# Will this change to a Trainium2 kernel pass its check?

The kernel runs 3 model parts in a row (siglip, confl, internlm) on the 8 cores of one Trainium2 chip. It is written with Tile and Bass and kept as a source tree under src/, which a build step joins into one file. The check builds it, runs it in the instruction-level simulator with the race detector on, and compares the outputs with a reference. The source before the change passes.

## The change

~~~diff
--- a/src/common/attention.py
+++ b/src/common/attention.py
@@ -50,7 +50,7 @@
 def out(nc, a, s, n, i, mix, bias, dh, rows):
     nc.vector.wait_ge(s.at_v, n + i + 1)
     nc.vector.tensor_scalar(mix(i % 2, i // 4), region(a, i, dh, rows), bias(i % 2), None, ALU.add).then_inc(s.at_x, 1)
-def run(nc, a, s, n, q, k, v, mix, bias, dh, rows, hooks):
+def run(nc, a, s, n, q, k, v, mix, bias, dh, rows):
     score(nc, a, s, n, 0, q, k)
     peak(nc, a, s, n, 0)
     power(nc, a, s, n, 0)
@@ -71,5 +71,4 @@
             weigh(nc, a, s, n, i - 1, v, dh, rows)
             if (i - 1) % 4 > 1:
                 out(nc, a, s, n, i - 1, mix, bias, dh, rows)
-        hooks.get(i, lambda: None)()
 
--- a/src/common/mlp.py
+++ b/src/common/mlp.py
@@ -18,14 +18,12 @@
         hooks.get(m, lambda: None)()
 def pieces(D):
     return [(u, lo, min(512, D - lo)) for u in range(2) for lo in range(0, D, 512)]
-def down(nc, a, s, h, n, D, lhs, sizes, w, ready, loaded, both, hooks, only=range(6), later=None):
+def down(nc, a, s, h, n, D, lhs, sizes, w, ready, loaded, both, hooks, later=None):
     t, part, count = nc.tensor, a[f"part{h}"], len(pieces(D)) // 2
     t.wait_ge(*loaded)
     t.wait_ge(s.dn_act, n[1])
     t.wait_ge(s.dn_dve, n[2])
     for q, (u, lo, cols) in enumerate(pieces(D)):
-        if q not in only:
-            continue
         ps, dve = a.f32(2 + q % 2, cols), both and q % 2
         if q > 1:
             t.wait_ge(*((s.dn_dve, n[2] + q // 2) if dve else (s.dn_act, n[1] + (q // 2 if both else q - 1))))
--- a/src/confl/attn.py
+++ b/src/confl/attn.py
@@ -9,10 +9,9 @@
     k = lambda hd: a["kT"][rows(hd), 0, :]
     v = lambda c, hd: a["V"][:, c, hd * DH : hd * DH + DH]
     mix = lambda hd, h: a["mixT"][rows(hd), 0, h * 256 : h * 256 + 256]
-    piece = lambda q: lambda: project(nc, a, s, stream, 0, outs, pieces, True, range(2 * q, 2 * q + 2))
-    attention.run(nc, a, s, n, q, k, v, mix, lambda hd: 0.0, DH, 64, {5: piece(0), 6: piece(1)})
-    project(nc, a, s, stream, 1, outs, tuple(x + y for x, y in zip(pieces, (4, 2, 2))), False)
-def project(nc, a, s, stream, h, outs, pieces, both, only=range(4)):
-    lhs = lambda m, u: a["mixT"][:, 0, h * 256 + u * 128 : h * 256 + u * 128 + 128]
-    mlp.down(nc, a, s, h, pieces, D, lhs, [128], a["cw_o"], [(s.at_x, outs + 2 * h + 2)], stream.at(plan.WO), both, {}, only)
+    attention.run(nc, a, s, n, q, k, v, mix, lambda hd: 0.0, DH, 64)
+    for h in range(2):
+        lhs = lambda m, u: a["mixT"][:, 0, h * 256 + u * 128 : h * 256 + u * 128 + 128]
+        before = tuple(x + h * y for x, y in zip(pieces, (4, 2, 2)))
+        mlp.down(nc, a, s, h, before, D, lhs, [128], a["cw_o"], [(s.at_x, outs + 2 * h + 2)], stream.at(plan.WO), True, {})
 
--- a/src/confl/qkv.py
+++ b/src/confl/qkv.py
@@ -6,7 +6,7 @@
 ALU = mybir.AluOpType
 ACT = mybir.ActivationFunctionType
 ACC, SWAP, VT = (0, 1, 4), (7, 2), 3
-def project(nc, a, s, stream, h, arrived, copies, vec, hook=lambda: None):
+def project(nc, a, s, stream, h, arrived, copies, vec, hooks={}):
     t, v, hall, w = nc.tensor, nc.vector, a[f"hall{h}"], a["cw_qkv"]
     cols = slice(h * 256, h * 256 + 256)
     t.wait_ge(s.gat[h], ARRIVE * arrived)
@@ -17,8 +17,7 @@
         for c in range(K):
             x = t.matmul(a.f32(ACC[i], 256), w[:, i, c, :], tokens.half(hall, c), start=c == 0, stop=c == K - 1)
         x.then_inc(s.rot_pe, 1)
-        if i == 1:
-            hook()
+        hooks.get(i, lambda: None)()
         if i < 2:
             v.wait_ge(s.rot_pe, 6 * h + i + 1)
             raw = a["qraw"] if i == 0 else a["kraw"]
--- a/src/internlm/keys.py
+++ b/src/internlm/keys.py
@@ -2,7 +2,7 @@
 GROUP = 8
 def chunk(nc, a, s, stream, c, banks):
     t = nc.tensor
-    t.wait_ge(*stream.at(plan.KEYS + c))
+    t.wait_ge(*stream.at(plan.KEYS + c + c // 4))
     for i in range(2):
         ps, n = a.b16(banks[i]), 2 * c + i
         if n > 1:
--- a/src/internlm/mix.py
+++ b/src/internlm/mix.py
@@ -10,7 +10,7 @@
     for b in range(B):
         part, c = divmod(b, plan.VB)
         if c == 0:
-            t.wait_ge(*stream.at(plan.VALS + part))
+            t.wait_ge(*stream.at(plan.VALS[part]))
         x = t.matmul(out[:, b, :], a[f"v{part}"][:, c, :], a["iPT"][:, b, :], start=False, stop=b == B - 1, skip_group_check=True)
     x.then_inc(s.il_pe, 1)
     nc.vector.wait_ge(s.il_pe, 7)
--- a/src/internlm/plan.py
+++ b/src/internlm/plan.py
@@ -1,7 +1,7 @@
 KEYS = 42
-W = KEYS + 8
+W = KEYS + 9
 WO, ICOS, ISIN = range(W + 6, W + 9)
-VALS = W + 9
+VALS = (KEYS + 4, W + 11, W + 9, W + 10)
 KB, VB = 16, 32
 def vectors(vec, ins):
     for t in range(2):
@@ -9,11 +9,10 @@
 def keys(nc, a, stream, ins, chunks):
     src = ins["internlm_k_past"].rearrange("b k s e -> s (b k) e")
     for c in chunks:
-        stream.load(nc.sync, KEYS + c, a["kTc"][:, KB * c : KB * c + KB, :], src[:, KB * c : KB * c + KB, :])
-def values(nc, a, stream, ins):
+        stream.load(nc.sync, KEYS + c + c // 4, a["kTc"][:, KB * c : KB * c + KB, :], src[:, KB * c : KB * c + KB, :])
+def values(nc, a, stream, ins, c):
     src = ins["internlm_v_past"].rearrange("b k s e -> s (b k) e")
-    for c in range(4):
-        stream.load(nc.sync, VALS + c, a[f"v{c}"][:, :, :], src[:, VB * c : VB * c + VB, :])
+    stream.load(nc.sync, VALS[c], a[f"v{c}"][:, :, :], src[:, VB * c : VB * c + VB, :])
 def weights(nc, a, stream, ins):
     lo, i = 0, W
     for n in ("w_q", "w_k", "w_v"):
--- a/src/schedule.py
+++ b/src/schedule.py
@@ -41,6 +41,8 @@
     nc.tensor.wait_ge(s.col_act, 1)
     vectors.columns(nc, a, vs, a["rowS"], ps, loaded, s.vec_pe, slice(18, None))
 def later_loads(nc, a, s, stream, ins):
+    nc.sync.wait_ge(s.v_pe, 4)
+    iplan.values(nc, a, stream, ins, 0)
     nc.sync.wait_ge(s.vec_pe, 3)
     for h in range(2):
         nc.sync.wait_ge(s.gat[h], 16)
@@ -49,9 +51,11 @@
     nc.sync.wait_ge(s.gat[1], 48)
     iplan.weights(nc, a, stream, ins)
     iplan.last(nc, a, stream, ins)
+    iplan.values(nc, a, stream, ins, 2)
+    iplan.values(nc, a, stream, ins, 3)
     nc.sync.wait_ge(s.dn_pe, 40)
-    nc.sync.wait_ge(s.gat[1], 64)
-    iplan.values(nc, a, stream, ins)
+    nc.sync.wait_ge(s.conv, 16)
+    iplan.values(nc, a, stream, ins, 1)
 def blocks(nc, a, s, stream, vs, vc, vt, full):
     S, C = (lambda n: a["vecS"][:, vs.col[n] :]), (lambda n: a["vecC"][:, vc.col[n] :])
     C1 = lambda n: C(n)[:, 0:1]
@@ -89,31 +93,30 @@
     table(nc, a, ACT.Silu, 1)
     tables.turn(nc, a, s)
     up1 = lambda h, hooks: ff.up(nc, a, s, stream, h, "f1", 10 + 4 * h, 2, C("b_f1up"), cplan.F1UP, hooks)
-    down1 = lambda h, hooks: ff.down(nc, a, s, stream, h, "f1", 10 + 4 * h, (24 + 4 * h, 21 + 4 * h, 3), cplan.F1DOWN, hooks)
-    up1(0, {0: lambda: take(1), 1: lambda: go(1, 1, 0)})
+    down1 = lambda h, hooks: ff.down(nc, a, s, stream, h, "f1", 10 + 4 * h, (24 + 4 * h, 18 + 4 * h, 6), cplan.F1DOWN, hooks)
+    up1(0, {2: lambda: take(1), 3: lambda: go(1, 1, 0)})
     down1(0, {0: lambda: out(1, 1)})
     nc.tensor.wait_ge(s.tab_dve, 3)
     key(0)
     up1(1, {1: lambda: got(0, 2, "b_f1down", 0.5), 2: lambda: go(0, 2, 1), 3: lambda: out(0, 2)})
     down1(1, {})
-    cqkv.project(nc, a, s, stream, 0, 3, (29, 3), C1, lambda: got(1, 2, "b_f1down", 0.5))
-    go(1, 2, 1)
+    cqkv.project(nc, a, s, stream, 0, 3, (26, 6), C1, {1: lambda: got(1, 2, "b_f1down", 0.5), 2: lambda: go(1, 2, 1)})
     out(1, 2)
     cqkv.rotate(nc, a, s, 0)
-    cqkv.project(nc, a, s, stream, 1, 3, (29, 3), C1)
+    cqkv.project(nc, a, s, stream, 1, 3, (26, 6), C1)
     table(nc, a, ACT.Exp, 2)
     cqkv.rotate(nc, a, s, 1)
     for h in range(2):
         outputs.send(nc, s, full[0], a[f"y0_{h}"][:, :], h, s.yout0)
-    attn.run(nc, a, s, stream, 8, 4, (32, 29, 3))
+    attn.run(nc, a, s, stream, 8, 4, (32, 26, 6))
     table(nc, a, ACT.Sigmoid, 3)
     for h in range(2):
         got(h, 3, "b_o", 1.0)
         go(h, 3, 2)
         out(h, 3)
     key(1)
-    nc.tensor.wait_ge(s.dn_act, 35)
-    nc.tensor.wait_ge(s.dn_dve, 5)
+    nc.tensor.wait_ge(s.dn_act, 30)
+    nc.tensor.wait_ge(s.dn_dve, 10)
     conv.glu(nc, a, s, stream, 0, 4, C1)
     key(2)
     conv.glu(nc, a, s, stream, 1, 4, C1)
@@ -127,17 +130,17 @@
     conv.norm(nc, a, s, C1)
     nc.tensor.wait_ge(s.kt_act, 10)
     for j, h in enumerate((1, 0)):
-        conv.project(nc, a, s, stream, h, (40 + 4 * j, 35 + 2 * j, 5 + 2 * j), {})
+        conv.project(nc, a, s, stream, h, (40 + 4 * j, 30 + 2 * j, 10 + 2 * j), {})
     nc.tensor.wait_ge(s.cv_dve, 4)
-    key(5)
-    got(1, 4, "b_pw2", 1.0)
-    go(1, 4, 3)
-    out(1, 4)
-    for c in range(6, 8):
+    for h in (1, 0):
+        got(h, 4, "b_pw2", 1.0)
+        go(h, 4, 3)
+        out(h, 4)
+    for c in range(5, 8):
         key(c)
     up2 = lambda j, h, hooks: ff.up(nc, a, s, stream, h, "f2", 18 + 4 * j, 5, C("b_f2up"), cplan.F2UP, hooks)
-    down2 = lambda j, h, hooks, later=None: ff.down(nc, a, s, stream, h, "f2", 18 + 4 * j, (48 + 4 * j, 39 + 4 * j, 9), cplan.F2DOWN, hooks, later)
-    up2(0, 1, {0: lambda: got(0, 4, "b_pw2", 1.0), 1: lambda: go(0, 4, 3), 3: lambda: out(0, 4)})
+    down2 = lambda j, h, hooks, later=None: ff.down(nc, a, s, stream, h, "f2", 18 + 4 * j, (48 + 4 * j, 34 + 4 * j, 14), cplan.F2DOWN, hooks, later)
+    up2(0, 1, {})
     down2(0, 1, {})
     up2(1, 0, {3: lambda: got(1, 5, "b_f2down", 0.5)})
     def last_norm():
@@ -178,7 +181,7 @@
         prologue(nc, a, s, stream, ins, vs, vc, vt)
         later_loads(nc, a, s, stream, ins)
         blocks(nc, a, s, stream, vs, vc, vt, full)
-        for sem, n in ((s.gat[1], 96), (s.y_dve, 3), (s.yout0, 16 * 8), (s.il_dve, 1), (s.dn_act, 47), (s.dn_dve, 9), (s.up_act, 26), *(stream.at(iplan.ISIN + c) for c in range(5))):
+        for sem, n in ((s.gat[1], 96), (s.y_dve, 3), (s.yout0, 16 * 8), (s.il_dve, 1), (s.dn_act, 42), (s.dn_dve, 14), (s.up_act, 26), *(stream.at(iplan.ISIN + c) for c in range(4))):
             nc.sync.wait_ge(sem, n)
         nc.sync.nop().then_inc(s.fin, 1)
     outputs.store(nc.sync, outs[0], full[0])
--- a/src/siglip/layer.py
+++ b/src/siglip/layer.py
@@ -41,13 +41,13 @@
     vectors.spread(nc, a, (4, 7), a["brow"][:, 2:4, :], a["normS"], (stream.at(plan.GM), stream.at(plan.BM)), (s.tab_pe, 0), (s.tab_act, 0))
     nc.tensor.wait_ge(s.tab_act, 2)
     nc.vector.wait_ge(s.tab_act, 2)
-    piece = lambda q: lambda: project(nc, a, s, stream, 0, True, range(2 * q, 2 * q + 2))
-    attention.run(nc, a, s, 0, q, k, v, mix, bias, DH, 0, {5: piece(0), 6: piece(1), 7: piece(2)})
-    project(nc, a, s, stream, 1, False)
-def project(nc, a, s, stream, h, both, only=range(6)):
+    attention.run(nc, a, s, 0, q, k, v, mix, bias, DH, 0)
+    for h in range(2):
+        project(nc, a, s, stream, h)
+def project(nc, a, s, stream, h):
     lhs = lambda m, u: a["mixT"][0:DH, m, h * 256 + u * 128 : h * 256 + u * 128 + 128]
     ready = [(s.at_x, 2 * h + 1), (s.at_x, 2 * h + 2)]
-    mlp.down(nc, a, s, h, (6 * h, 3 * h, 3 * h), D, lhs, [DH, DH], a["sw_o"], ready, stream.at(plan.WO), both, {}, only)
+    mlp.down(nc, a, s, h, (6 * h, 3 * h, 3 * h), D, lhs, [DH, DH], a["sw_o"], ready, stream.at(plan.WO), True, {})
 def settle(nc, a, s, h):
     own.average(nc, a, s, h, 0)
     own.normalize(nc, a, s, h, 0, W, EPS, a["normS"][:, 0, :], a["normS"][:, 1, :])
@@ -59,7 +59,7 @@
     lhs = lambda m, u: a[f"hid{h}"][0 : FF[m], m, u * 128 : u * 128 + 128]
     ready = [(s.up_act, 5 * h + m + 1) for m in range(5)]
     nc.tensor.wait_ge(*stream.at(plan.DOWN_T))
-    mlp.down(nc, a, s, h, (12 + 6 * h, 9 + 6 * h, 3), D, lhs, FF, a["sw_down"], ready, stream.at(plan.DOWN), False, hooks)
+    mlp.down(nc, a, s, h, (12 + 6 * h, 6 + 6 * h, 6), D, lhs, FF, a["sw_down"], ready, stream.at(plan.DOWN), False, hooks)
 def collect(nc, a, s, stream, h):
     own.total(nc, a, s, h, 0, W, a["brow"][:, 0, 0:W], stream.at(plan.BO))
     own.update(nc, a, s, h, 0, W)
~~~

## Review

The change moves loads of v0, v2 and v3 earlier and reorders projections. Which files make up src/, and where may the memory placement be set?

~~~text
$ wc -l src/*
    1 src/NAME
  206 src/build.py
   27 src/common/arena.py
   74 src/common/attention.py
   24 src/common/consts.py
    8 src/common/exchange.py
   50 src/common/mlp.py
   12 src/common/outputs.py
   52 src/common/own.py
   47 src/common/plan.py
   21 src/common/rsqrt.py
   17 src/common/sems.py
   13 src/common/split.py
   10 src/common/stream.py
    4 src/common/tokens.py
   51 src/common/vectors.py
    6 src/common/warm.py
   17 src/confl/attn.py
   30 src/confl/chain.py
    5 src/confl/config.py
   65 src/confl/conv.py
   11 src/confl/ff.py
   38 src/confl/plan.py
   48 src/confl/qkv.py
   37 src/confl/tables.py
    3 src/internlm/config.py
   14 src/internlm/keys.py
   44 src/internlm/mix.py
   29 src/internlm/plan.py
   60 src/internlm/qkv.py
   49 src/internlm/scores.py
   29 src/internlm/spread.py
    6 src/main.py
  199 src/schedule.py
    4 src/siglip/config.py
   54 src/siglip/entry.py
   65 src/siglip/layer.py
   28 src/siglip/plan.py
   65 src/siglip/qkv.py
 1523 total
~~~

The listing gave the files of src/, with src/common/plan.py and src/common/arena.py as places where memory may be set. Which offsets does src/common/plan.py state for the tiles v0 to v3?

~~~text
$ cat -n src/common/plan.py | sed -n '1,47p'
1	from concourse import mybir
2	BF, F = mybir.dt.bfloat16, mybir.dt.float32
3	SLAB = 208896
4	def chain(o, end, *items):
5	    out = {}
6	    for name, shape, dtype in items:
7	        n = 4 if dtype == F else 2
8	        for s in shape[1:]:
9	            n *= s
10	        out[name] = (o, shape, dtype)
11	        o += -(-n // 32) * 32
12	    assert o <= end, (items[0][0], o, end)
13	    return out
14	def tables():
15	    yield chain(0, 2176, ("ident", [128, 128], BF), ("sel", [128, 2, 32], BF), ("gsum", [128, 128], F), ("selg", [4, 128], BF), ("perm", [128, 128], BF),
16	                ("fold", [128, 32], F), ("ident32", [128, 128], F), ("junk", [128, 8], F))
17	    yield chain(2176, 11072, ("biasA", [128, 9], BF), ("gainA", [128, 9], F), ("colC", [128, 96], BF), ("vecS", [128, 64], F), ("vecC", [128, 96], F), ("taps", [128, 15], F),
18	                ("brow", [4, 8, 288], BF), ("qkvb", [128, 6], F))
19	    yield chain(11072, 22528, ("xown", [128, 2, 288], F), ("xn0", [128, 288], BF), ("xn1", [128, 288], BF), ("tmp0", [128, 288], F), ("tmp1", [128, 288], F),
20	                ("normO", [128, 2, 256], BF), ("hsend0", [128, 288], BF), ("hsend1", [128, 288], BF), ("st", [128, 2, 6], F),
21	                ("mv", [128, 2, 2], F), ("tot", [128, 2, 4], F), ("nw", [128, 2, 2, 4], F), ("y0_0", [128, 288], BF), ("y0_1", [128, 288], BF), ("y1_0", [128, 256], BF), ("y1_1", [128, 256], BF), ("y2", [128, 256], BF))
22	    yield chain(22528, 55296, ("hall0", [128, 8, 288], BF), ("hall1", [128, 8, 288], BF), ("part0", [128, 2, 1152], BF), ("part1", [128, 2, 1152], BF),
23	                ("recv0", [128, 2, 1152], BF), ("recv1", [128, 2, 1152], BF), ("hid0", [128, 5, 256], BF), ("hid1", [128, 5, 256], BF))
24	    yield chain(22528, 50176, ("h1", [128, 9, 512], BF), ("xnat", [128, 4, 1152], BF), ("xn1_0", [128, 1152], BF), ("xn1_1", [128, 1152], BF),
25	                ("st1", [128, 4, 3, 6], F), ("mv1", [128, 4, 2], F), ("nx1", [128, 2, 2], F), ("nw1", [128, 2, 2, 2], F), ("x64", [64, 1152], BF))
26	    yield chain(50176, 55296, ("y2all", [128, 8, 256], BF))
27	    yield chain(55296, 67776, ("qT", [128, 2, 512], BF), ("kT", [128, 2, 512], BF), ("V", [128, 4, 144], BF), ("P", [128, 3, 512], BF),
28	                ("PT", [128, 2, 512], BF), ("mixT", [128, 2, 512], BF), ("sm", [128, 4, 4], F))
29	    yield chain(67776, 86272, ("cs", [128, 2, 4, 32], BF), ("cexp", [128, 8, 128], BF), ("cosT", [128, 512], BF), ("sinT", [128, 512], BF), ("swap", [128, 128], BF),
30	                ("diag", [128, 15, 128], BF), ("uT", [128, 526], BF), ("qraw", [128, 512], BF), ("kraw", [128, 512], BF), ("vraw", [128, 2, 256], BF), ("rt", [128, 2, 256], F),
31	                ("sig", [128, 2, 256], F), ("cst", [128, 4, 6], F), ("cmv", [128, 4, 2], F), ("csq", [128, 2, 4], F), ("ctot", [128, 2, 4], F), ("cstall", [128, 8, 8], F), ("cn", [128, 4, 128], BF))
32	    yield chain(67776, 86272, ("hI", [128, 8, 128], BF), ("it1", [128, 384], F), ("it2", [128, 384], F), ("rot", [128, 384], F), ("vN", [128, 128], BF),
33	                ("snew", [128, 2], F), ("qb", [128, 256], BF), ("qI", [128, 128, 2], BF), ("sT", [128, 256], F), ("im", [128, 4], F), ("isum", [128, 8], F),
34	                ("iP", [128, 2, 128], F), ("iPb", [128, 2, 128], BF), ("idiag", [128, 2, 128], BF), ("iPT", [128, 128, 2], BF), ("mixI", [128, 256], BF))
35	    yield chain(77536, 86272, ("rowL", [4, 10, 256], BF))
36	    yield chain(94880, 128480, ("sw_qkv", [128, 3, 9, 144], BF), ("sw_o", [72, 2, 1152], BF), ("sw_up", [128, 9, 538], BF), ("sw_down", [128, 5, 1152], BF))
37	    yield chain(94464, 102656, ("v0", [128, 32, 128], BF))
38	    yield chain(144864, 153056, ("v1", [128, 32, 128], BF))
39	    yield chain(102656, 110848, ("iw_o", [128, 2, 2048], BF))
40	    yield chain(112096, 128480, ("v2", [128, 32, 128], BF), ("v3", [128, 32, 128], BF))
41	    yield chain(128480, 175584, ("cw_f1up", [128, 8, 512], BF), ("cw_f1down", [128, 4, 1024], BF), ("cw_qkv", [128, 3, 8, 128], BF), ("cw_o", [128, 1, 1024], BF),
42	                ("cw_pw1", [128, 2, 8, 128], BF), ("cw_pw2", [128, 1, 1024], BF), ("cw_f2up", [128, 8, 512], BF), ("cw_f2down", [128, 4, 1024], BF))
43	    yield chain(128480, 144864, ("iw_qkv", [128, 16, 512], BF))
44	    yield chain(175584, SLAB, ("kTc", [128, 128, 128], BF), ("ics", [128, 2, 64], BF))
45	    yield chain(55296, 67776, ("rowS", [1, 5632], BF))
46	    yield chain(191968, 208352, ("rowT", [1, 1920], BF), ("sg_qkv", [128, 3, 9, 144], BF))
47	    yield chain(86272, 94464, ("normS", [128, 2, 288], BF), ("normL", [128, 8, 256], BF))
~~~

src/schedule.py, at 199 lines, holds the order of the blocks. What order and waits does src/schedule.py state in its first 80 lines?

~~~text
$ cat -n src/schedule.py | sed -n '1,80p'
1	from concourse import mybir
2	from src.common import consts, outputs, own, plan, vectors
3	from src.common.arena import Arena
4	from src.common.sems import Sems
5	from src.common.stream import Stream
6	from src.common.warm import table, warm
7	from src.confl import attn, chain, conv, ff, tables
8	from src.confl import plan as cplan
9	from src.confl import qkv as cqkv
10	from src.internlm import keys, mix, scores, spread
11	from src.internlm import plan as iplan
12	from src.internlm import qkv as iqkv
13	from src.siglip import entry
14	from src.siglip import layer as siglip
15	from src.siglip import plan as splan
16	ACT = mybir.ActivationFunctionType
17	BF = mybir.dt.bfloat16
18	TAIL = "junk hI it1 it2 rot vN snew qb qI sT im isum iP iPb idiag iPT hall1 ident ident32 ics iw_qkv kTc xown recv0 sel selg brow st mv tot nw tmp0 normO gsum y1_0 y1_1"
19	LAST = "vN idiag iPT v0 v1 v2 v3 mixI iw_o part0 recv0 perm y1_1 sel y2 y2all"
20	LATER = "y2 y2all mixI y1_0 hI it1 it2 rot vN snew qb qI sT im isum iP iPb idiag iPT".split()
21	def prologue(nc, a, s, stream, ins, vs, vc, vt):
22	    splan.vectors(vs, ins)
23	    vectors.load(nc.scalar, vs, a["rowS"], s.vec_in)
24	    splan.load(nc, a, stream, ins)
25	    consts.make(nc, a, s)
26	    splan.load_rest(nc, a, stream, ins)
27	    pid = nc.sync.partition_id()
28	    cplan.load(nc, a, stream, ins, pid)
29	    cplan.vectors(vc, vt, ins, pid)
30	    iplan.vectors(vc, ins)
31	    vectors.load(nc.sync, vt, a["rowT"], s.vec_in3)
32	    vectors.load_columns(nc.sync, vc, a["colC"], s.vec_in2)
33	    iplan.keys(nc, a, stream, ins, range(4))
34	    nc.tensor.wait_ge(s.con_dve, 1)
35	    ps, loaded = a.f32(7, vs.w), (s.vec_in, 16 * len(vs.loads))
36	    vectors.columns(nc, a, vs, a["rowS"], ps, loaded, s.vec_pe, slice(0, 18))
37	    nc.scalar.wait_ge(s.vec_pe, 1)
38	    nc.scalar.copy(a["biasA"][:, :], ps[:, 0:9])
39	    nc.scalar.copy(a["gainA"][:, :], ps[:, 9:18]).then_inc(s.col_act, 1)
40	    entry.residual_load(nc, a, s, ins, nc.gpsimd.partition_id())
41	    nc.tensor.wait_ge(s.col_act, 1)
42	    vectors.columns(nc, a, vs, a["rowS"], ps, loaded, s.vec_pe, slice(18, None))
43	def later_loads(nc, a, s, stream, ins):
44	    nc.sync.wait_ge(s.vec_pe, 3)
45	    for h in range(2):
46	        nc.sync.wait_ge(s.gat[h], 16)
47	        nc.sync.wait_ge(s.up_pe, 5 * h + 1)
48	        iplan.keys(nc, a, stream, ins, range(4 + 2 * h, 6 + 2 * h))
49	    nc.sync.wait_ge(s.gat[1], 48)
50	    iplan.weights(nc, a, stream, ins)
51	    iplan.last(nc, a, stream, ins)
52	    nc.sync.wait_ge(s.dn_pe, 40)
53	    nc.sync.wait_ge(s.gat[1], 64)
54	    iplan.values(nc, a, stream, ins)
55	def blocks(nc, a, s, stream, vs, vc, vt, full):
56	    S, C = (lambda n: a["vecS"][:, vs.col[n] :]), (lambda n: a["vecC"][:, vc.col[n] :])
57	    C1 = lambda n: C(n)[:, 0:1]
58	    key = lambda c: keys.chunk(nc, a, s, stream, c, (4, 7))
59	    got = lambda h, k, row, factor: chain.collect(nc, a, s, h, k, cplan.ROW[row][1], factor, stream.at(cplan.ROW[row][0]))
60	    take = lambda h: chain.handover(nc, a, s, h, 1, 288, stream.at(splan.BD))
61	    go = lambda h, k, n: chain.settle(nc, a, s, h, k, n)
62	    out = lambda h, k: own.launch(nc, a, s, h, k, 256)
63	    def finish():
64	        vectors.keep(nc, a.f32(7, vs.w), a["vecS"][:, 0 : vs.w], (s.vec_pe, 2), s.vec_dve)
65	        for eng in (nc.scalar, nc.vector, nc.tensor):
66	            eng.wait_ge(s.vec_dve, 1)
67	    siglip.start(nc, a, s, stream, S("b_q"), finish)
68	    siglip.mixes(nc, a, s, stream)
69	    table(nc, a, ACT.Gelu_apprx_tanh, 0)
70	    for h in range(2):
71	        siglip.collect(nc, a, s, stream, h)
72	        siglip.settle(nc, a, s, h)
73	        own.launch(nc, a, s, h, 0, 288)
74	    nc.tensor.wait_ge(s.at_x, 4)
75	    tables.norms(nc, a, s, stream)
76	    nc.vector.wait_ge(s.tab_act, 7)
77	    nc.tensor.wait_ge(s.tab_act, 7)
78	    up_bias = a["vecS"][:, vs.col["b_up"] : vs.col["b_up"] + 4], S("b_up_t")
79	    siglip.up(nc, a, s, stream, 0, up_bias, {})
80	    vectors.columns(nc, a, vt, a["rowT"], a.f32(4, 15), (s.vec_in3, 16), s.vec_pe)
~~~

What order and waits does src/schedule.py state in lines 81 to 160?

~~~text
$ cat -n src/schedule.py | sed -n '81,160p'
81	    vectors.keep(nc, a.f32(4, 15), a["taps"][:, :], (s.vec_pe, 3), s.vec_dve)
82	    vectors.keep(nc, a["colC"][:, 0 : vc.w], a["vecC"][:, 0 : vc.w], (s.vec_in2, 16 * len(vc.loads)), s.vec_dve)
83	    for eng in (nc.scalar, nc.vector):
84	        eng.wait_ge(s.vec_dve, 3)
85	    tables.expand(nc, a, s, stream, a["taps"])
86	    siglip.down(nc, a, s, stream, 0, {})
87	    siglip.up(nc, a, s, stream, 1, up_bias, {2: lambda: take(0), 4: lambda: go(0, 1, 0)})
88	    siglip.down(nc, a, s, stream, 1, {1: lambda: out(0, 1)})
89	    table(nc, a, ACT.Silu, 1)
90	    tables.turn(nc, a, s)
91	    up1 = lambda h, hooks: ff.up(nc, a, s, stream, h, "f1", 10 + 4 * h, 2, C("b_f1up"), cplan.F1UP, hooks)
92	    down1 = lambda h, hooks: ff.down(nc, a, s, stream, h, "f1", 10 + 4 * h, (24 + 4 * h, 21 + 4 * h, 3), cplan.F1DOWN, hooks)
93	    up1(0, {0: lambda: take(1), 1: lambda: go(1, 1, 0)})
94	    down1(0, {0: lambda: out(1, 1)})
95	    nc.tensor.wait_ge(s.tab_dve, 3)
96	    key(0)
97	    up1(1, {1: lambda: got(0, 2, "b_f1down", 0.5), 2: lambda: go(0, 2, 1), 3: lambda: out(0, 2)})
98	    down1(1, {})
99	    cqkv.project(nc, a, s, stream, 0, 3, (29, 3), C1, lambda: got(1, 2, "b_f1down", 0.5))
100	    go(1, 2, 1)
101	    out(1, 2)
102	    cqkv.rotate(nc, a, s, 0)
103	    cqkv.project(nc, a, s, stream, 1, 3, (29, 3), C1)
104	    table(nc, a, ACT.Exp, 2)
105	    cqkv.rotate(nc, a, s, 1)
106	    for h in range(2):
107	        outputs.send(nc, s, full[0], a[f"y0_{h}"][:, :], h, s.yout0)
108	    attn.run(nc, a, s, stream, 8, 4, (32, 29, 3))
109	    table(nc, a, ACT.Sigmoid, 3)
110	    for h in range(2):
111	        got(h, 3, "b_o", 1.0)
112	        go(h, 3, 2)
113	        out(h, 3)
114	    key(1)
115	    nc.tensor.wait_ge(s.dn_act, 35)
116	    nc.tensor.wait_ge(s.dn_dve, 5)
117	    conv.glu(nc, a, s, stream, 0, 4, C1)
118	    key(2)
119	    conv.glu(nc, a, s, stream, 1, 4, C1)
120	    table(nc, a, ACT.Silu, 4)
121	    nc.tensor.wait_ge(s.kt_act, 6)
122	    iqkv.fold(nc, a, s, stream, C("ilm_g0"), 0)
123	    conv.taps(nc, a, s)
124	    iqkv.fold(nc, a, s, stream, C("ilm_g1"), 1)
125	    for c in (3, 4):
126	        keys.chunk(nc, a, s, stream, c, (2, 3))
127	    conv.norm(nc, a, s, C1)
128	    nc.tensor.wait_ge(s.kt_act, 10)
129	    for j, h in enumerate((1, 0)):
130	        conv.project(nc, a, s, stream, h, (40 + 4 * j, 35 + 2 * j, 5 + 2 * j), {})
131	    nc.tensor.wait_ge(s.cv_dve, 4)
132	    key(5)
133	    got(1, 4, "b_pw2", 1.0)
134	    go(1, 4, 3)
135	    out(1, 4)
136	    for c in range(6, 8):
137	        key(c)
138	    up2 = lambda j, h, hooks: ff.up(nc, a, s, stream, h, "f2", 18 + 4 * j, 5, C("b_f2up"), cplan.F2UP, hooks)
139	    down2 = lambda j, h, hooks, later=None: ff.down(nc, a, s, stream, h, "f2", 18 + 4 * j, (48 + 4 * j, 39 + 4 * j, 9), cplan.F2DOWN, hooks, later)
140	    up2(0, 1, {0: lambda: got(0, 4, "b_pw2", 1.0), 1: lambda: go(0, 4, 3), 3: lambda: out(0, 4)})
141	    down2(0, 1, {})
142	    up2(1, 0, {3: lambda: got(1, 5, "b_f2down", 0.5)})
143	    def last_norm():
144	        own.average(nc, a, s, 1, 5)
145	        chain.final(nc, a, s, 1, 5)
146	        spread.square(nc, a, s)
147	    def last_spread():
148	        spread.average(nc, a, s, 11)
149	        spread.normalize(nc, a, s)
150	    rest = []
151	    down2(1, 0, {0: last_norm, 2: last_spread}, rest)
152	    spread.launch(nc, a, s)
153	    nc.gpsimd.wait_ge(s.gat[1], 96)
154	    for send in rest:
155	        send()
156	def tail(nc, a, s, stream, full):
157	    got = lambda: chain.collect(nc, a, s, 0, 5, cplan.ROW["b_f2down"][1], 0.5, stream.at(cplan.B_F2))
158	    outputs.send(nc, s, full[1], a["y1_1"][:, :], 1, s.yout1)
159	    iqkv.project(nc, a, s, 6, got)
160	    table(nc, a, ACT.Exp, 5)
~~~

The iplan loads at src/schedule.py lines 33 to 54 pass indices to stream.load. How does src/common/stream.py turn an index into a semaphore and a count?

~~~text
$ cat -n src/common/stream.py | sed -n '1,10p'
1	RING = 16
2	class Stream:
3	    def __init__(self, tc):
4	        self.ring = [tc.alloc_semaphore(f"load{i}") for i in range(RING)]
5	    def at(self, i):
6	        return self.ring[i % RING], 16 * (i // RING + 1)
7	    def load(self, eng, i, out, in_):
8	        if i >= RING:
9	            eng.wait_ge(self.ring[i % RING], 16 * (i // RING))
10	        eng.dma_start(out=out, in_=in_).then_inc(self.ring[i % RING], 16)
~~~

The new plan of the values uses KEYS + 4 and W + 9 to W + 11 as indices. What does src/internlm/plan.py load, in which order and under which indices, before the change?

~~~text
$ cat -n src/internlm/plan.py | sed -n '1,29p'
1	KEYS = 42
2	W = KEYS + 8
3	WO, ICOS, ISIN = range(W + 6, W + 9)
4	VALS = W + 9
5	KB, VB = 16, 32
6	def vectors(vec, ins):
7	    for t in range(2):
8	        vec.add(f"ilm_g{t}", ins["internlm_g_a"][1024 * t : 1024 * t + 1024], 8)
9	def keys(nc, a, stream, ins, chunks):
10	    src = ins["internlm_k_past"].rearrange("b k s e -> s (b k) e")
11	    for c in chunks:
12	        stream.load(nc.sync, KEYS + c, a["kTc"][:, KB * c : KB * c + KB, :], src[:, KB * c : KB * c + KB, :])
13	def values(nc, a, stream, ins):
14	    src = ins["internlm_v_past"].rearrange("b k s e -> s (b k) e")
15	    for c in range(4):
16	        stream.load(nc.sync, VALS + c, a[f"v{c}"][:, :, :], src[:, VB * c : VB * c + VB, :])
17	def weights(nc, a, stream, ins):
18	    lo, i = 0, W
19	    for n in ("w_q", "w_k", "w_v"):
20	        w = ins[f"internlm_{n}"]
21	        for t in range(2):
22	            out = a["iw_qkv"][:, 8 * t : 8 * t + 8, lo : lo + w.shape[1]]
23	            stream.load(nc.sync, i, out, w[1024 * t : 1024 * t + 1024, :].rearrange("(p c) n -> p c n", c=8))
24	            i += 1
25	        lo += w.shape[1]
26	def last(nc, a, stream, ins):
27	    stream.load(nc.sync, WO, a["iw_o"][:, :, :], ins["internlm_w_o"].rearrange("(g p) n -> p g n", p=128))
28	    for i, n in ((ICOS, "cos"), (ISIN, "sin")):
29	        stream.load(nc.sync, i, a["ics"][:, i - ICOS, :], ins[f"internlm_{n}"].broadcast_to([128, 64]))
~~~

The first wait of the changed later_loads is v_pe at 4, and the bytes of v0 overlap sw_qkv. Who increments v_pe in src/siglip/qkv.py, and which reads of sw_qkv stand before it?

~~~text
$ cat -n src/siglip/qkv.py | sed -n '1,65p'
1	from concourse import mybir
2	from src.siglip import plan
3	from src.siglip.config import DH, HEADS, K, QKV, SCALE
4	ALU = mybir.AluOpType
5	ACT = mybir.ActivationFunctionType
6	BANKS = (4, 7, 5, 6)
7	def fold(nc, a, s, stream):
8	    t, w, ps, bias = nc.tensor, a["sw_qkv"], a.f32(0, 6), a["biasA"]
9	    t.wait_ge(s.col_act, 1)
10	    for i in range(3):
11	        t.wait_ge(*stream.at(plan.WQ + i))
12	        for hd in range(HEADS):
13	            out = ps[0:DH, 2 * i + hd : 2 * i + hd + 1]
14	            for c in range(K):
15	                x = t.matmul(out, w[:, i, c, hd * DH : hd * DH + DH], bias[:, c : c + 1], start=c == 0, stop=c == K - 1, skip_group_check=True)
16	    x.then_inc(s.fold_pe, 1)
17	def scale(nc, a, s, stream, i):
18	    nc.vector.wait_ge(s.col_act, 1)
19	    nc.vector.wait_ge(*stream.at(plan.WQ + i))
20	    gain = a["gainA"][:, :].unsqueeze(2).broadcast_to([128, K, QKV])
21	    nc.vector.tensor_tensor(a["sg_qkv"][:, i, :, :], a["sw_qkv"][:, i, :, :], gain, ALU.mult).then_inc(s.fold_w, 1)
22	def scale_k(nc, a, s, stream):
23	    nc.scalar.wait_ge(s.col_act, 1)
24	    nc.scalar.wait_ge(*stream.at(plan.WK))
25	    for c in range(K):
26	        x = nc.scalar.activation(a["sg_qkv"][:, 1, c, :], a["sw_qkv"][:, 1, c, :], ACT.Copy, scale=a["gainA"][:, c : c + 1])
27	    x.then_inc(s.fold_k, 1)
28	def biases(nc, a, s, rows):
29	    nc.vector.wait_ge(s.fold_pe, 1)
30	    nc.vector.tensor_tensor(a["qkvb"][0:DH, :], a.f32(0, 6)[0:DH, :], rows[0:DH, 0:6], ALU.add).then_inc(s.fold_dve, 1)
31	def keys(nc, a, s, h):
32	    t, h1, w = nc.tensor, a["h1"], a["sg_qkv"]
33	    t.wait_ge(s.n1_act, 2 * h + 2)
34	    t.wait_ge(s.n1_evd, 2 * h + 2)
35	    for g in range(4):
36	        i, hd = g // 2, g % 2
37	        t.wait_ge(*((s.fold_w, 1), (s.fold_k, 1))[i])
38	        ps = a.f32(BANKS[g])[0:DH, h * 256 : h * 256 + 256]
39	        for c in range(K):
40	            x = t.matmul(ps, w[:, i, c, hd * DH : hd * DH + DH], h1[:, c, h * 256 : h * 256 + 256], start=c == 0, stop=c == K - 1, skip_group_check=True)
41	        x.then_inc(s.qk_pe, 1)
42	def keep(nc, a, s):
43	    nc.vector.wait_ge(s.fold_dve, 1)
44	    for g in range(4):
45	        i, hd = g // 2, g % 2
46	        ps, b = a.f32(BANKS[g])[0:DH, :], a["qkvb"][0:DH, g : g + 1]
47	        if i:
48	            nc.scalar.wait_ge(s.fold_dve, 1)
49	            nc.scalar.wait_ge(s.qk_pe, 5 + g)
50	            nc.scalar.activation(a["kT"][0:DH, hd, :], ps, ACT.Identity, bias=b).then_inc(s.qk_act, 1)
51	        else:
52	            nc.vector.wait_ge(s.qk_pe, 5 + g)
53	            nc.vector.tensor_scalar(a["qT"][0:DH, hd, :], ps, b, SCALE, ALU.add, ALU.mult).then_inc(s.qk_dve, 1)
54	def values(nc, a, s):
55	    t, h1, w = nc.tensor, a["h1"], a["sg_qkv"]
56	    t.wait_ge(s.fold_w, 2)
57	    t.wait_ge(s.fold_dve, 1)
58	    for u in range(4):
59	        ps = a.f32(u, QKV)
60	        for c in range(K):
61	            x = t.matmul(ps, h1[:, c, u * 128 : u * 128 + 128], w[:, 2, c, :], start=c == 0, stop=c == K - 1)
62	        x.then_inc(s.v_pe, 1)
63	        eng, sem = ((nc.scalar, s.v_act), (nc.vector, s.v_dve))[u % 2]
64	        eng.wait_ge(s.v_pe, u + 1)
65	        (eng.tensor_copy if u % 2 else eng.copy)(a["V"][:, u, 0:QKV], ps).then_inc(sem, 1)
~~~

The change drops the only argument of mlp.down and passes both as true for both halves of the projections after attention, where half 1 had false. How does src/common/mlp.py count dn_pe, dn_act and dn_dve and place the pieces before the change?

~~~text
$ cat -n src/common/mlp.py | sed -n '1,50p'
1	from concourse import mybir
2	from src.common import exchange, tokens
3	from src.common.exchange import ARRIVE
4	ACT = mybir.ActivationFunctionType
5	def up(nc, a, s, h, n, K, w, sizes, func, bias, arrived, loaded, hooks):
6	    t, hall, hid = nc.tensor, a[f"hall{h}"], a[f"hid{h}"]
7	    t.wait_ge(s.gat[h], ARRIVE * arrived)
8	    t.wait_ge(*loaded)
9	    for m, rows in enumerate(sizes):
10	        ps = a.f32((n + m) % 2, 256)
11	        if n + m > 1:
12	            t.wait_ge(s.up_act, n + m - 1)
13	        for c in range(K):
14	            i = t.matmul(ps[0:rows, :], w(c, m), tokens.half(hall, c), start=c == 0, stop=c == K - 1)
15	        i.then_inc(s.up_pe, 1)
16	        nc.scalar.wait_ge(s.up_pe, n + m + 1)
17	        nc.scalar.activation(hid[0:rows, m, :], ps[0:rows, :], func, bias=bias(m)[0:rows, 0:1]).then_inc(s.up_act, 1)
18	        hooks.get(m, lambda: None)()
19	def pieces(D):
20	    return [(u, lo, min(512, D - lo)) for u in range(2) for lo in range(0, D, 512)]
21	def down(nc, a, s, h, n, D, lhs, sizes, w, ready, loaded, both, hooks, only=range(6), later=None):
22	    t, part, count = nc.tensor, a[f"part{h}"], len(pieces(D)) // 2
23	    t.wait_ge(*loaded)
24	    t.wait_ge(s.dn_act, n[1])
25	    t.wait_ge(s.dn_dve, n[2])
26	    for q, (u, lo, cols) in enumerate(pieces(D)):
27	        if q not in only:
28	            continue
29	        ps, dve = a.f32(2 + q % 2, cols), both and q % 2
30	        if q > 1:
31	            t.wait_ge(*((s.dn_dve, n[2] + q // 2) if dve else (s.dn_act, n[1] + (q // 2 if both else q - 1))))
32	        for m, rows in enumerate(sizes):
33	            if q == 0 or (u == 1 and lo == 0):
34	                t.wait_ge(*ready[m] if q == 0 else ready[-1])
35	            i = t.matmul(ps, lhs(m, u), w[0:rows, m, lo : lo + cols], start=m == 0, stop=m == len(sizes) - 1)
36	        i.then_inc(s.dn_pe, 1)
37	        eng = nc.vector if dve else nc.scalar
38	        eng.wait_ge(s.dn_pe, n[0] + q + 1)
39	        out = part[:, u, lo : lo + cols]
40	        (eng.tensor_copy(out, ps) if dve else eng.copy(out, ps)).then_inc(s.dn_dve if dve else s.dn_act, 1)
41	        hooks.get(q, lambda: None)()
42	        if q % count == count - 1:
43	            u and hooks.get("last", lambda: None)()
44	            copies = n[1] + (q // 2 if both else q) + 1, n[2] + ((q + 1) // 2 if both else 0)
45	            send = lambda u=u, copies=copies: scatter(nc, a, s, h, u, D, copies)
46	            send() if later is None else later.append(send)
47	def scatter(nc, a, s, h, u, D, copies):
48	    nc.gpsimd.wait_ge(s.dn_act, copies[0])
49	    nc.gpsimd.wait_ge(s.dn_dve, copies[1])
50	    exchange.scatter(nc, s, a[f"recv{h}"][:, u : u + 1, 0:D], a[f"part{h}"][:, u : u + 1, 0:D], s.sct[h][u])
~~~

src/siglip/qkv.py lines 8 to 26 read sw_qkv on the tensor, vector and scalar engines, and line 62 increments v_pe after waits on fold_w and fold_dve. Which ops of src/common/own.py do the moved out hooks run, and on which engine?

~~~text
$ cat -n src/common/own.py | sed -n '1,52p'
1	from concourse import mybir
2	from src.common import exchange
3	from src.common.exchange import ARRIVE
4	from src.common.rsqrt import rsqrt
5	ALU = mybir.AluOpType
6	BANK = 5
7	def total(nc, a, s, h, k, W, bias, *loaded):
8	    t, ps, recv, sel = nc.tensor, a.f32(BANK + h, W), a[f"recv{h}"], a["sel"]
9	    t.wait_ge(s.own_dve[h], 2 * k)
10	    for load in loaded:
11	        t.wait_ge(*load)
12	    t.matmul(ps[:, :], a["selg"][:, :], bias, start=True, stop=False, skip_group_check=True)
13	    for u in range(2):
14	        t.wait_ge(s.sct[h][u], ARRIVE * (k + 1))
15	        for g in range(4):
16	            i = t.matmul(ps[32 * g : 32 * g + 32, :], sel[:, u, :], recv[:, u, g * W : g * W + W], start=False, stop=u == 1, skip_group_check=True)
17	    i.then_inc(s.own_pe[h], 1)
18	def update(nc, a, s, h, k, W, factor=1.0):
19	    v, x = nc.vector, a["xown"][:, h, 0:W]
20	    v.wait_ge(s.own_pe[h], 2 * k + 1)
21	    v.scalar_tensor_tensor(x, a.f32(BANK + h, W), factor, x, ALU.mult, ALU.add)
22	    v.drain()
23	    rows(nc, a, s, h, W)
24	def rows(nc, a, s, h, W):
25	    v, st, mv = nc.vector, a["st"][:, h, :], a["mv"][:, h, :]
26	    v.bn_stats(st, a["xown"][:, h, 0:W])
27	    v.drain()
28	    v.bn_aggr(mv, st)
29	    v.drain()
30	    v.scalar_tensor_tensor(mv[:, 1:2], mv[:, 0:1], mv[:, 0:1], mv[:, 1:2], ALU.mult, ALU.add).then_inc(s.own_dve[h], 1)
31	def average(nc, a, s, h, k):
32	    nc.tensor.wait_ge(s.own_dve[h], 2 * k + 1)
33	    nc.tensor.matmul(a.f32(BANK + h, 2), a["gsum"][:, :], a["mv"][:, h, :], start=True, stop=True).then_inc(s.own_pe[h], 1)
34	def moments(nc, a, s, h, k, eps):
35	    v, ps, tot = nc.vector, a.f32(BANK + h, 2), a["tot"][:, h, :]
36	    v.wait_ge(s.own_pe[h], 2 * k + 2)
37	    v.tensor_scalar(tot[:, 1:2], ps[:, 1:2], eps, None, ALU.add)
38	    v.drain()
39	    v.scalar_tensor_tensor(tot[:, 2:3], ps[:, 0:1], ps[:, 0:1], tot[:, 1:2], ALU.mult, ALU.subtract)
40	    return ps[:, 0:1], rsqrt(v, tot[:, 2:3], a["nw"][:, h, :, 0:1])
41	def normalize(nc, a, s, h, k, W, eps, gain, bias):
42	    v, xn, tmp, K = nc.vector, a[f"xn{h}"][:, 0:W], a[f"tmp{h}"][:, 0:W], W // 32
43	    mean, r = moments(nc, a, s, h, k, eps)
44	    v.scalar_tensor_tensor(tmp, a["xown"][:, h, 0:W], mean, gain, ALU.subtract, ALU.mult)
45	    v.drain()
46	    v.scalar_tensor_tensor(xn, tmp, r, bias, ALU.mult, ALU.add)
47	    v.drain()
48	    v.transpose(a[f"hsend{h}"][:, 0:W].rearrange("p (c t) -> p c t", c=K), xn.rearrange("p (q c) -> p c q", c=K)).then_inc(s.own_dve[h], 1)
49	def launch(nc, a, s, h, k, W):
50	    nc.gpsimd.wait_ge(s.own_dve[h], 2 * k + 2)
51	    exchange.gather(nc, s, a[f"hall{h}"][:, :, 0:W], a[f"hsend{h}"][:, 0:W], s.gat[h])
52	    nc.gpsimd.wait_ge(s.gat[h], ARRIVE * (k + 1))
~~~

The wait before the load of v1 changes from gat[1] at 64 to conv at 16. How does src/confl/conv.py use conv and the banks?

~~~text
$ cat -n src/confl/conv.py | sed -n '1,65p'
1	from concourse import mybir
2	from src.common import exchange, mlp, tokens
3	from src.common.exchange import ARRIVE
4	from src.common.rsqrt import rsqrt
5	from src.confl import plan
6	from src.confl.config import D, EPS, K, TAPS
7	ALU = mybir.AluOpType
8	ACT = mybir.ActivationFunctionType
9	AX = mybir.AxisListType
10	GLU = ((0, 1), (2, 3))
11	CV = (4, 7, 0, 1)
12	def glu(nc, a, s, stream, h, arrived, vec):
13	    t, hall, w = nc.tensor, a[f"hall{h}"], a["cw_pw1"]
14	    t.wait_ge(s.gat[h], ARRIVE * arrived)
15	    for i in (1, 0):
16	        t.wait_ge(*stream.at(plan.PW1U + i))
17	        for c in range(K):
18	            x = t.matmul(a.f32(GLU[h][i], 256), w[:, i, c, :], tokens.half(hall, c), start=c == 0, stop=c == K - 1)
19	        x.then_inc(s.glu_pe, 1)
20	    nc.scalar.wait_ge(s.glu_pe, 2 * h + 1)
21	    nc.scalar.activation(a["sig"][:, h, :], a.f32(GLU[h][1], 256), ACT.Sigmoid, bias=vec("b_gate")).then_inc(s.glu_act, 1)
22	    nc.vector.wait_ge(s.glu_act, h + 1)
23	    nc.vector.wait_ge(s.glu_pe, 2 * h + 2)
24	    nc.vector.scalar_tensor_tensor(a["uT"][:, 7 + 256 * h : 263 + 256 * h], a.f32(GLU[h][0], 256), vec("b_u"), a["sig"][:, h, :], ALU.add, ALU.mult).then_inc(s.glu_dve, 1)
25	def taps(nc, a, s):
26	    p, v = nc.tensor, nc.vector
27	    for t in range(4):
28	        p.wait_ge(s.glu_dve, 2 if t else 1)
29	        for j in range(TAPS):
30	            x = p.matmul(a.f32(CV[t], 128), a["uT"][:, t * 128 + j : t * 128 + j + 128], a["diag"][:, j, :], start=j == 0, stop=j == TAPS - 1)
31	        x.then_inc(s.cv_pe, 1)
32	        v.wait_ge(s.cv_pe, t + 1)
33	        v.bn_stats(a["cst"][:, t, :], a.f32(CV[t], 128))
34	        v.drain()
35	        v.bn_aggr(a["cmv"][:, t, :], a["cst"][:, t, :])
36	    mv, sq = a["cmv"], a["csq"][:, 0, :]
37	    v.drain()
38	    v.tensor_tensor(sq, mv[:, :, 0], mv[:, :, 0], ALU.mult)
39	    v.drain()
40	    v.tensor_tensor(mv[:, :, 1], mv[:, :, 1], sq, ALU.add).then_inc(s.cst_dve, 1)
41	    nc.gpsimd.wait_ge(s.cst_dve, 1)
42	    exchange.gather(nc, s, a["cstall"][:, :, :], mv[:, :, :].rearrange("p t z -> p (t z)"), s.conv)
43	def norm(nc, a, s, vec):
44	    v, tot, sq = nc.vector, a["ctot"], a["csq"][:, 0, :]
45	    v.wait_ge(s.conv, ARRIVE)
46	    v.tensor_reduce(tot[:, :, :], a["cstall"][:, :, :].rearrange("p r (t z) -> p z t r", z=2), AX.X, ALU.add)
47	    v.drain()
48	    v.tensor_scalar(tot[:, :, :], tot[:, :, :], 0.125, None, ALU.mult)
49	    v.drain()
50	    v.tensor_tensor(sq, tot[:, 0, :], tot[:, 0, :], ALU.mult)
51	    v.drain()
52	    v.scalar_tensor_tensor(tot[:, 1, :], sq, EPS, tot[:, 1, :], ALU.subtract, ALU.subtract)
53	    rs = rsqrt(v, tot[:, 1, :], a["csq"])
54	    v.drain()
55	    for t in range(4):
56	        h = t // 2
57	        v.tensor_scalar(a["cn"][:, t, :], a.f32(CV[t], 128), tot[:, 0, t : t + 1], rs[:, t : t + 1], ALU.subtract, ALU.mult).then_inc(s.cv_dve, 1)
58	        nc.tensor.wait_ge(s.cv_dve, t + 1)
59	        nc.tensor.transpose(a.b16(5 + h, 256)[:, (t % 2) * 128 : (t % 2) * 128 + 128], a["cn"][:, t, :], a["ident"][:, :]).then_inc(s.cv_tr, 1)
60	        if t % 2:
61	            nc.scalar.wait_ge(s.cv_tr, t + 1)
62	            nc.scalar.activation(a["mixT"][:, 0, h * 256 : h * 256 + 256], a.b16(5 + h, 256), ACT.Silu, bias=vec("b_dw"), scale=vec("g_dw")).then_inc(s.cv_act, 1)
63	def project(nc, a, s, stream, h, pieces, hooks):
64	    lhs = lambda m, u: a["mixT"][:, 0, h * 256 + u * 128 : h * 256 + u * 128 + 128]
65	    mlp.down(nc, a, s, h, pieces, D, lhs, [128], a["cw_pw2"], [(s.cv_act, h + 1)], stream.at(plan.PW2), True, hooks)
~~~

src/siglip/qkv.py showed v_pe at line 62, but not the order of fold, scale, keys and values on each engine. In which order does src/siglip/layer.py issue them, and what follows?

~~~text
$ cat -n src/siglip/layer.py | sed -n '1,65p'
1	from concourse import mybir
2	from src.common import attention, exchange, mlp, own, vectors
3	from src.siglip import entry, plan, qkv
4	from src.siglip.config import D, DH, EPS, FF, K, W
5	ACT = mybir.ActivationFunctionType
6	def start(nc, a, s, stream, rows, finish):
7	    for pair in range(2):
8	        for j in range(2):
9	            entry.statistics(nc, a, 2 * pair + j, stream.at(plan.X0 + 2 * pair + j))
10	        entry.normalize(nc, a, s, pair)
11	        if pair == 0:
12	            qkv.scale(nc, a, s, stream, 0)
13	        for j in range(2):
14	            entry.turn(nc, a, s, 2 * pair + j)
15	            entry.keep(nc, a, s, 2 * pair + j)
16	        if pair == 0:
17	            qkv.scale_k(nc, a, s, stream)
18	            finish()
19	        else:
20	            qkv.scale(nc, a, s, stream, 2)
21	        qkv.keys(nc, a, s, pair)
22	    qkv.fold(nc, a, s, stream)
23	    qkv.biases(nc, a, s, rows)
24	    qkv.keep(nc, a, s)
25	    qkv.values(nc, a, s)
26	    entry.residual(nc, a, s)
27	def mixes(nc, a, s, stream):
28	    q = lambda hd, t: a["qT"][0:DH, hd, t * 128 : t * 128 + 128]
29	    k = lambda hd: a["kT"][0:DH, hd, :]
30	    v = lambda c, hd: a["V"][:, c, hd * DH : hd * DH + DH]
31	    mix = lambda hd, h: a["mixT"][0:DH, hd, h * 256 : h * 256 + 256]
32	    bias = lambda hd: a["qkvb"][0:DH, 4 + hd : 5 + hd]
33	    for sem in (s.qk_dve, s.qk_act, s.v_act, s.v_dve):
34	        nc.tensor.wait_ge(sem, 2)
35	    nc.gpsimd.wait_ge(s.v_pe, 4)
36	    nc.gpsimd.wait_ge(s.res_pe, 2)
37	    exchange.credit(nc, s, s.free, *(a[n][:] for n in ("recv0", "recv1", "hall0", "hall1")))
38	    nc.gpsimd.wait_ge(s.free, exchange.ARRIVE)
39	    nc.vector.wait_ge(s.res_act, 2)
40	    nc.tensor.wait_ge(s.res_act, 2)
41	    vectors.spread(nc, a, (4, 7), a["brow"][:, 2:4, :], a["normS"], (stream.at(plan.GM), stream.at(plan.BM)), (s.tab_pe, 0), (s.tab_act, 0))
42	    nc.tensor.wait_ge(s.tab_act, 2)
43	    nc.vector.wait_ge(s.tab_act, 2)
44	    piece = lambda q: lambda: project(nc, a, s, stream, 0, True, range(2 * q, 2 * q + 2))
45	    attention.run(nc, a, s, 0, q, k, v, mix, bias, DH, 0, {5: piece(0), 6: piece(1), 7: piece(2)})
46	    project(nc, a, s, stream, 1, False)
47	def project(nc, a, s, stream, h, both, only=range(6)):
48	    lhs = lambda m, u: a["mixT"][0:DH, m, h * 256 + u * 128 : h * 256 + u * 128 + 128]
49	    ready = [(s.at_x, 2 * h + 1), (s.at_x, 2 * h + 2)]
50	    mlp.down(nc, a, s, h, (6 * h, 3 * h, 3 * h), D, lhs, [DH, DH], a["sw_o"], ready, stream.at(plan.WO), both, {}, only)
51	def settle(nc, a, s, h):
52	    own.average(nc, a, s, h, 0)
53	    own.normalize(nc, a, s, h, 0, W, EPS, a["normS"][:, 0, :], a["normS"][:, 1, :])
54	def up(nc, a, s, stream, h, bias, hooks):
55	    cols = a["sw_up"][:, :, 0:512].rearrange("p c (q m) -> p c m q", m=4)
56	    w = lambda c, m: cols[:, c, m, :] if m < 4 else a["sw_up"][:, c, 512:538]
57	    mlp.up(nc, a, s, h, 5 * h, K, w, FF, ACT.Gelu_apprx_tanh, lambda m: bias[0][:, m : m + 1] if m < 4 else bias[1][:, 0:1], 1, stream.at(plan.UP), hooks)
58	def down(nc, a, s, stream, h, hooks):
59	    lhs = lambda m, u: a[f"hid{h}"][0 : FF[m], m, u * 128 : u * 128 + 128]
60	    ready = [(s.up_act, 5 * h + m + 1) for m in range(5)]
61	    nc.tensor.wait_ge(*stream.at(plan.DOWN_T))
62	    mlp.down(nc, a, s, h, (12 + 6 * h, 9 + 6 * h, 3), D, lhs, FF, a["sw_down"], ready, stream.at(plan.DOWN), False, hooks)
63	def collect(nc, a, s, stream, h):
64	    own.total(nc, a, s, h, 0, W, a["brow"][:, 0, 0:W], stream.at(plan.BO))
65	    own.update(nc, a, s, h, 0, W)
~~~

src/siglip/layer.py lines 11 to 25 put scale, scale_k, keys and fold ahead of values. The tiles that share bytes with v0 to v3 are sw_qkv, sw_up, sw_down, cw_qkv and cw_o in src/common/plan.py. Which lines of src/ name one of these tiles?

~~~text
$ grep -rnE 'sw_qkv|sw_up|sw_down|sw_o|cw_qkv|cw_o\b|cw_\{|\[f"v\{' src
src/internlm/mix.py:14:        x = t.matmul(out[:, b, :], a[f"v{part}"][:, c, :], a["iPT"][:, b, :], start=False, stop=b == B - 1, skip_group_check=True)
src/internlm/plan.py:16:        stream.load(nc.sync, VALS + c, a[f"v{c}"][:, :, :], src[:, VB * c : VB * c + VB, :])
src/common/plan.py:36:    yield chain(94880, 128480, ("sw_qkv", [128, 3, 9, 144], BF), ("sw_o", [72, 2, 1152], BF), ("sw_up", [128, 9, 538], BF), ("sw_down", [128, 5, 1152], BF))
src/common/plan.py:41:    yield chain(128480, 175584, ("cw_f1up", [128, 8, 512], BF), ("cw_f1down", [128, 4, 1024], BF), ("cw_qkv", [128, 3, 8, 128], BF), ("cw_o", [128, 1, 1024], BF),
src/confl/ff.py:6:    cols = a[f"cw_{f}up"][:, :, :].rearrange("p c (q m) -> p c m q", m=len(FF))
src/confl/ff.py:11:    mlp.down(nc, a, s, h, pieces, D, lhs, FF, a[f"cw_{f}down"], ready, stream.at(load), False, hooks, later=later)
src/confl/attn.py:17:    mlp.down(nc, a, s, h, pieces, D, lhs, [128], a["cw_o"], [(s.at_x, outs + 2 * h + 2)], stream.at(plan.WO), both, {}, only)
src/confl/plan.py:23:        put(WQ + i, a["cw_qkv"][:, i, :, :], rows(g(f"w_{n}"), 8))
src/confl/plan.py:24:    put(WO, a["cw_o"][:, :, :], rows(g("w_o"), 1))
src/confl/qkv.py:10:    t, v, hall, w = nc.tensor, nc.vector, a[f"hall{h}"], a["cw_qkv"]
src/siglip/layer.py:50:    mlp.down(nc, a, s, h, (6 * h, 3 * h, 3 * h), D, lhs, [DH, DH], a["sw_o"], ready, stream.at(plan.WO), both, {}, only)
src/siglip/layer.py:55:    cols = a["sw_up"][:, :, 0:512].rearrange("p c (q m) -> p c m q", m=4)
src/siglip/layer.py:56:    w = lambda c, m: cols[:, c, m, :] if m < 4 else a["sw_up"][:, c, 512:538]
src/siglip/layer.py:62:    mlp.down(nc, a, s, h, (12 + 6 * h, 9 + 6 * h, 3), D, lhs, FF, a["sw_down"], ready, stream.at(plan.DOWN), False, hooks)
src/siglip/plan.py:19:        stream.load(nc.sync, WQ + i, a["sw_qkv"][:, i, :, :], rows(g(n), 9))
src/siglip/plan.py:23:    put(WO, a["sw_o"][:, :, :], g("w_o").rearrange("(h p) n -> p h n", p=DH))
src/siglip/plan.py:24:    put(UP, a["sw_up"][:, :, :], rows(g("w_up"), 9))
src/siglip/plan.py:25:    put(DOWN, a["sw_down"][:, 0:4, :], rows(g("w_down")[0:512, :], 4))
src/siglip/plan.py:26:    put(DOWN_T, a["sw_down"][0:26, 4, :], g("w_down")[512:538, :])
src/siglip/qkv.py:8:    t, w, ps, bias = nc.tensor, a["sw_qkv"], a.f32(0, 6), a["biasA"]
src/siglip/qkv.py:21:    nc.vector.tensor_tensor(a["sg_qkv"][:, i, :, :], a["sw_qkv"][:, i, :, :], gain, ALU.mult).then_inc(s.fold_w, 1)
src/siglip/qkv.py:26:        x = nc.scalar.activation(a["sg_qkv"][:, 1, c, :], a["sw_qkv"][:, 1, c, :], ACT.Copy, scale=a["gainA"][:, c : c + 1])
~~~

The grep listed the readers of sw_qkv, sw_up, sw_down, cw_qkv and cw_o. Does the changed kernel pass the check?

## Verdict

1. The change loads v0, v2 and v3 earlier, renumbers the loads, projects after attention with both engines copying, and moves norm hooks.
2. v0 (94464 to 102656) covers sw_qkv. dn_pe 40 guarded it; now v_pe 4 does. Its readers (siglip/qkv.py 15, 21, 26) finish before values: the tensor engine waits fold_w 2, fold_k 1 and fold_dve 1, the last behind fold_pe.
3. v2 and v3 (112096 to 128480) overlap the end of sw_up and cover sw_down. gat[1] at 48 needs a third gather, which follows sct of f1 down, issued on the tensor engine after siglip.down(1).
4. v1 covers cw_qkv and cw_o. dn_pe 40 = 12 + 12 + 8 + 8 still follows both readers; conv 16 comes from the gather at conv.py 42, which does not need v1.
5. Ring order: v0 46, keys 47 to 50, weights 51 to 56, last 57 to 59, then 60, 61, 62, all on sync in that order. Load 62 waits for 46 on ring 14, so the final four waits cover v0.
6. Copies: act 6, 18, 26, 30, 34, 42 and dve 6, 6, 6, 10, 14, 14 match the new bases, so banks 2 and 3 stay guarded.
7. Hooks: the moved launches out(1, 4) and out(0, 4) follow the scatters of both conv projections on gpsimd. The weightiest risk, v0 over sw_qkv, is closed. The kernel likely passes.

Forecast: passes.

## The check

~~~text
tile_stack_siglip_confl_internlm.py: 37 modules, 1352 lines
Relative error of output 0 in the simulator: 3.627e-03
Relative error of output 1 in the simulator: 4.877e-03
Relative error of output 2 in the simulator: 6.304e-03
1 passed
~~~

## What the pass rests on

The changed kernel passed. The early load of v0 over sw_qkv is held back by the wait for v_pe at 4 in later_loads of src/schedule.py. Without that wait, does the race detector name the transfer into v0 against a reader of sw_qkv?

The sync wait for v_pe at 4 guards bytes 94880 to 102656, which sw_qkv and v0 share. It puts the transfer into v0 after the reads of sw_qkv by the tensor engine in fold, the vector engine in scale and the scalar engine in scale_k. Without it the wait that stream.load sets for v0 is the one for load 30 on ring 14, and the completion of that load says nothing of those reads. The race detector should then report a data race between the transfer into v0 and a reader of sw_qkv.

~~~diff
--- a/src/schedule.py
+++ b/src/schedule.py
@@ -41,7 +41,6 @@
     nc.tensor.wait_ge(s.col_act, 1)
     vectors.columns(nc, a, vs, a["rowS"], ps, loaded, s.vec_pe, slice(18, None))
 def later_loads(nc, a, s, stream, ins):
-    nc.sync.wait_ge(s.v_pe, 4)
     iplan.values(nc, a, stream, ins, 0)
     nc.sync.wait_ge(s.vec_pe, 3)
     for h in range(2):
~~~

The build should succeed, and the simulator should stop with RaceCondition between the write of v0 by the sync transfer and a read of sw_qkv, likely by the tensor engine in fold or the vector engine in scale.

~~~text
tile_stack_siglip_confl_internlm.py: 37 modules, 1351 lines
E   concourse.bass_interp.WorkerRaceCondition: Worker process crashed during simulation: 1 (exit code 1), 2 (exit code 1), 3 (exit code 1), 4 (exit code 1), 5 (exit code 1), 6 (exit code 1), 7 (exit code 1), 8 (exit code 1)
E   Worker 1 raised bass_rust.RaceCondition: Single-core race (core 0)
E   WRITE(timed_kernel/v0_191) without proper synchronization with prior op READ(timed_kernel/sw_qkv_187) which is DVE instruction #29, but this WRITE is only synchronized with DVE instructions through #0. The current op is SDMA packets on HWDGE queue of SP (qSPDynamicHW) engines 0,1,2,3,4,5,6,7,8,9,10,11,12,13,14,15 (#58 on engine 0).
E   Prior Instruction I-448 : DVE TensorTensor wait:S[load4]>=16 out=[dt.bfloat16@timed_kernel/sg_qkv_209_set:[[3888, 128], [1, 1296]]] in=[dt.bfloat16@timed_kernel/sw_qkv_187_set:[[3888, 128], [1, 1296]], dt.float32@timed_kernel/gainA_103_set:[[9, 128], [1, 9], [0, 144]]] op=AluOpType.mult  update:S[fold_w]++1 layer=timed_kernel
E   Current Instruction I-372 :  SP DMACopy wait:S[load14]>=32 out=[dt.bfloat16@timed_kernel/v0_191_set:[[4096, 128], [128, 32], [1, 128]]] in=[dt.bfloat16@internlm_v_past_set:[[512, 32], [16384, 32], [1, 512]]] queue=qSPDynamicHW mode=Copy oob_is_err=True cce_op=AluOpType.bypass single_packet=False dst_dge_shape=(262144, 4, 256, 32, 1048576, 32, 0, 1) ant_dge_precooked=False  update:S[load14]+=16 layer=timed_kernel
E   Prior READ AP: PhysicalAccessPattern(ap=[[3888, 128], [1, 1296]], offset=0, dtype=dt.bfloat16, dynamic_ap_info=None, memref='timed_kernel/sw_qkv_187', memsetref='timed_kernel/sw_qkv_187_set', shape_register=None, bass_ap=None)
E   Current WRITE AP: PhysicalAccessPattern(ap=[[16384, 32], [128, 32], [4096, 4], [1, 128]], offset=0, dtype=dt.bfloat16, dynamic_ap_info=None, memref='timed_kernel/v0_191', memsetref='timed_kernel/v0_191_set', shape_register=None, bass_ap=None)
E   Shadow view of prior READ:17
E   Shadow view of current WRITE:621
E   Prior Instruction Traceback:
E     File "test_sim_stack_siglip_confl_internlm.py", line 1161, in test_tile_stack_siglip_confl_internlm
E       _rtest()
E     File "test_sim_stack_siglip_confl_internlm.py", line 867, in test_tile_stack_siglip_confl_internlm
E       _ret = tile_stack_siglip_confl_internlm_kernel(tc, ins, outs)
E     File "src/main.py:6, in tile_stack_siglip_confl_internlm_kernel
E       schedule__run(tc, ins, outs)
E     File "src/schedule.py:182, in schedule__run
E       schedule__blocks(nc, a, s, stream, vs, vc, vt, full)
E     File "src/schedule.py:70, in schedule__blocks
E       siglip_layer__start(nc, a, s, stream, S("b_q"), finish)
E     File "src/siglip/layer.py:12, in siglip_layer__start
E       siglip_qkv__scale(nc, a, s, stream, 0)
E     File "src/siglip/qkv.py:21, in siglip_qkv__scale
E       nc.vector.tensor_tensor(a["sg_qkv"][:, i, :, :], a["sw_qkv"][:, i, :, :], gain, siglip_qkv__ALU.mult).then_inc(s.fold_w, 1)
E   Current Instruction Traceback:
E     File "test_sim_stack_siglip_confl_internlm.py", line 1161, in test_tile_stack_siglip_confl_internlm
E       _rtest()
E     File "test_sim_stack_siglip_confl_internlm.py", line 867, in test_tile_stack_siglip_confl_internlm
E       _ret = tile_stack_siglip_confl_internlm_kernel(tc, ins, outs)
E     File "src/main.py:6, in tile_stack_siglip_confl_internlm_kernel
E       schedule__run(tc, ins, outs)
E     File "src/schedule.py:181, in schedule__run
E       schedule__later_loads(nc, a, s, stream, ins)
E     File "src/schedule.py:44, in schedule__later_loads
E       internlm_plan__values(nc, a, stream, ins, 0)
E     File "src/internlm/plan.py:15, in internlm_plan__values
E       stream.load(nc.sync, internlm_plan__VALS[c], a[f"v{c}"][:, :, :], src[:, internlm_plan__VB * c : internlm_plan__VB * c + internlm_plan__VB, :])
E     File "src/common/stream.py:10, in load
E       eng.dma_start(out=out, in_=in_).then_inc(self.ring[i % common_stream__RING], 16)
E   caused by RuntimeError: in instruction I-372: OpDebugInfo(OpDebugInfoData { op_name: None, tensorizer_id: None, filename: Some("tile_stack_siglip_confl_internlm.py"), lineno: Some(59), bass_funcname: Some("common_stream__Stream.load"), kernel_name: Some("test_tile_stack_siglip_confl_internlm:timed_kernel"), 
E   (The other workers' errors are in this exception's `raised`, and on stderr.)
1 failed
~~~

## Why

In src/common/plan.py, v0 takes bytes 94464 to 102656, which include those of sw_qkv. The changed later_loads in src/schedule.py sets a sync wait for v_pe at 4 before loading v0. In src/siglip/qkv.py the tensor engine increments v_pe in values, after its reads in fold and its waits on fold_w and fold_k, which follow the reads in scale and scale_k. Without that wait the run stopped with RaceCondition: the write of v0 was unordered with the vector engine's read in scale. The runs do not isolate the other reads, the waits for v1 to v3, the copy counts or the moved hooks.

Both passing versions loaded v0 behind a sync wait on a tensor-engine count that follows the readers of sw_qkv (dn_pe at 40, then v_pe at 4); the version without one failed.

Read before the verdict: src/common/plan.py:1-47, src/schedule.py:1-80, src/schedule.py:81-160, src/common/stream.py:1-10, src/internlm/plan.py:1-29, src/siglip/qkv.py:1-65, src/common/mlp.py:1-50, src/common/own.py:1-52, src/confl/conv.py:1-65, src/siglip/layer.py:1-65.
